# Will this change to a Trainium2 kernel pass its check?

The kernel runs 3 model parts in a row (pe, gru, lumina) on the 8 cores of one Trainium2 chip. It is written with Tile and Bass and kept as a source tree under src/, which a build step joins into one file. The check builds it, runs it in the instruction-level simulator with the race detector on, and compares the outputs with a reference. The source before the change passes.

## The change

~~~diff
--- a/src/common/banks.py
+++ b/src/common/banks.py
@@ -39,6 +39,7 @@
     ("l_score", (0, 1, 2), "l_att", "l_att", ()),
     ("l_max", (3, 4, 6), "l_att", "l_att", ()),
     ("l_out", (3, 4, 5), "l_att", "l_att", ("l_max",)),
+    ("l_turn", (0, 1), "l_att", "l_att", ("l_score",)),
     ("l_row", (7, 2), "l_att", "l_att", ("l_score",)),
     ("warm_att", (7,), "l_att", "l_att", ("l_row",)),
     ("early", (7,), "l_att", "l_att", ("l_row", "warm_att")),
--- a/src/common/softmax.py
+++ b/src/common/softmax.py
@@ -42,18 +42,9 @@
     k.act.after(*probs_free)
     ring.read[u] = (k.act, k.act.mark(nc.scalar.activation(out=probs, in_=ps, func=ACT.Exp, scale=scale)))
     return ring.read[u][1]
-def value_unit(k, out, values, probs, probs_mark, first, last):
-    k.pe.after(k.act, probs_mark)
-    return k.pe.mark(k.nc.tensor.matmul(out, lhsT=values, rhs=probs, start=first, stop=last))
 def weigh_unit(k, out, values, probs, mark, first, last):
     k.pe.after(k.act, mark)
     for t in range(out.shape[1]):
         inst = k.nc.tensor.matmul(out[:, t], lhsT=probs[:, t * P : (t + 1) * P], rhs=values, start=first and t == 0, stop=last, skip_group_check=True)
     return inst
-def halves(odd):
-    return (slice(64, 128), slice(0, 64)) if odd else (slice(0, 64), slice(64, 128))
-def log(k, out, sums):
-    return k.nc.scalar.activation(out=out, in_=sums, func=ACT.Ln)
-def inverse(k, out, logs):
-    return k.nc.scalar.activation(out=out, in_=logs, func=ACT.Exp, scale=-1.0)
 
--- a/src/lumina/attention.py
+++ b/src/lumina/attention.py
@@ -1,10 +1,11 @@
 from src.common import banks, softmax
 from src.common.names import ACT, AXIS, P
 from src.lumina.config import HEADS, SCALE, TILES, TOKENS
-BANKS_MAX, BANKS_ROW, BANKS_SCORE, BANKS_OUT = (banks.of(n) for n in ("l_max", "l_row", "l_score", "l_out"))
-def run(k, turns, v, beside, idle, spare):
+BANKS_MAX, BANKS_ROW, BANKS_SCORE, BANKS_OUT, BANKS_TURN = (banks.of(n) for n in ("l_max", "l_row", "l_score", "l_out", "l_turn"))
+EACH = 65
+def run(k, turns, v, beside, spare):
     nc, sb = k.nc, k.sb
-    maxima, rows, probs, done = {}, {}, {}, {}
+    maxima, rows, probs, divided = {}, {}, {}, {}
     turns[2].hold(k.pe)
     for h in range(HEADS):
         ps = sb.bank(BANKS_MAX[h])
@@ -35,22 +36,22 @@
     for h in range(HEADS):
         k.pe.after(k.dve, spared if h == HEADS - 1 else maxima[h])
         beside(h)
+        out = sb.bank(BANKS_OUT[h])[:, 0 : TILES * EACH].rearrange("p (t e) -> p t e", e=EACH)
         for t in range(TILES):
-            done[h] = softmax.value_unit(k, sb.bank(BANKS_OUT[h])[:, 0:TOKENS], sb.l_va[:, t, h], sb.l_PT[:, h, t], probs[h], t == 0, t == TILES - 1)
-    idle()
+            inst = softmax.weigh_unit(k, out, sb.l_va[:, t, h, 0:EACH], sb.l_PT[:, h, t], probs[h], t == 0, t == TILES - 1)
+        k.dve.after(k.pe, k.pe.mark(inst))
+        rec = sb.l_rec[:, h]
+        k.dve.chain(nc.vector.reciprocal(rec, out[:, :, 64]))
+        divided[h] = k.dve.mark(nc.vector.tensor_mul(sb.l_mixt[:, :, 64 * h : 64 * h + 64], out[:, :, 0:64], rec.unsqueeze(2).broadcast_to([P, TILES, 64])))
     mixed = {}
-    for group in ((0, 1), (2,)):
-        slot = group[0] // 2
-        for h in group:
-            mine, sums = softmax.halves(h == 1)
-            k.act.after(k.pe, done[h])
-            inst = softmax.log(k, sb.l_lnr[mine, slot], sb.bank(BANKS_OUT[h])[sums, 0:TOKENS])
-        k.act.chain(inst)
-        rows = slice(0, 64 * len(group))
-        k.dve.after(k.act, k.act.mark(softmax.inverse(k, sb.l_rl[rows, slot], sb.l_lnr[rows, slot])))
-        for h in group:
-            mine = softmax.halves(h == 1)[0]
-            k.dve.after(k.pe, done[h])
-            mixed[h] = k.dve.mark(nc.vector.tensor_mul(sb.l_mix[mine, h // 2], sb.bank(BANKS_OUT[h])[mine, 0:TOKENS], sb.l_rl[mine, slot]))
+    for slot, (heads, line, copy) in enumerate((((0, 1), k.act, nc.scalar.copy), ((2,), k.dve, nc.vector.tensor_copy))):
+        rows, cols = slice(0, 64 * len(heads)), slice(64 * heads[0], 64 * heads[-1] + 64)
+        ps = sb.bank_bf(BANKS_TURN[slot])[rows, 0:TOKENS]
+        k.pe.after(k.dve, divided[heads[-1]])
+        for t in range(TILES):
+            inst = nc.tensor.transpose(ps[:, t * P : (t + 1) * P], sb.l_mixt[:, t, cols], sb.k_ident[:, :])
+        line.after(k.pe, k.pe.mark(inst))
+        mark = line.mark(copy(sb.l_mix[rows, slot], ps))
+        mixed |= {h: (line, mark) for h in heads}
     return mixed
 
--- a/src/lumina/enter.py
+++ b/src/lumina/enter.py
@@ -50,6 +50,6 @@
     k.pool.after(k.pool, k.pool.n)
     nc.gpsimd.memset(sb.l_qa[64:128, :, :], 0.0)
     k.pool.chain(nc.gpsimd.memset(sb.l_ka[64:128, :, :], 1.0))
-    k.pool.chain(nc.gpsimd.memset(sb.l_va[:, :, :, :], 1.0))
+    k.pool.chain(nc.gpsimd.memset(sb.l_va[:, :, :, 64:65], 1.0))
     return k.pool.mark(nc.gpsimd.memset(sb.l_w_o[64:128, 1], 0.0))
 
--- a/src/lumina/layer.py
+++ b/src/lumina/layer.py
@@ -20,8 +20,7 @@
     def make(self):
         self.mark = self.turn()
 def weigh_heads(k, turns, v, early, spare):
-    mixed = attention.run(k, turns, v, early.seed, early.make, spare)
-    early.keep()
+    mixed = attention.run(k, turns, v, early.seed, spare)
     output.partials(k, mixed)
     return mixed
 def middle(k, x, idle, fill):
--- a/src/lumina/output.py
+++ b/src/lumina/output.py
@@ -13,7 +13,7 @@
         if m >= 4 and chunk == 0:
             k.pe.after(*spreads[m - 4])
         for h in ((0, 1), (2,))[chunk]:
-            k.pe.after(k.dve, mixed[h])
+            k.pe.after(*mixed[h])
         w = sb.l_w_o[:, chunk, m * P : (m + 1) * P]
         return nc.tensor.matmul(banks_of(m), lhsT=w, rhs=sb.l_mix[:, chunk], start=chunk == 0, stop=chunk == 1)
     for m in range(4):
--- a/src/lumina/plan.py
+++ b/src/lumina/plan.py
@@ -45,10 +45,10 @@
     ("l_t2", V0 + 29184, (P, 3, 256), BF, "l_qkv", "l_qkv"),
     ("l_qa", W_DN + 19456, (P, 3, 256), BF, "gru", "l_att"),
     ("l_ka", W_DN + 20992, (P, 3, 256), BF, "gru", "l_att"),
-    ("l_va", W_DN + 22528, (P, 2, 3, 128), BF, "gru", "l_att"),
+    ("l_va", W_DN + 22528, (P, 2, 3, 66), BF, "gru", "l_att"),
     ("l_PT", V0 + 35328, (P, 3, 2, 256), BF, "l_att", "l_att"),
-    ("l_lnr", V0 + 38400, (P, 2, 256), F32, "l_att", "l_att"),
-    ("l_rl", V0 + 40448, (P, 2, 256), F32, "l_att", "l_att"),
+    ("l_mixt", V0 + 38400, (P, 2, 192), BF, "l_att", "l_att"),
+    ("l_rec", V0 + 40448, (P, 3, 2), F32, "l_att", "l_att"),
     ("l_m2", V0 + 42496, (P, 6), BF, "l_att", "l_att"),
     ("l_mix", V0 + 42528, (P, 2, 256), BF, "l_in", "l_wo"),
     ("l_send", V0 + 43552, (P, 8, 12, 32), BF, "l_wo", "l_down"),
--- a/src/lumina/project.py
+++ b/src/lumina/project.py
@@ -45,10 +45,7 @@
     nc, sb = k.nc, k.sb
     ps = sb.bank(BANKS_V[t])[:, 0:192]
     k.act.after(k.pe, mark)
-    for head in range(3):
-        at = 64 * (head % 2)
-        inst = nc.scalar.copy(sb.l_va[:, t, head, at : at + 64], ps[:, 64 * head : 64 * head + 64])
-    return k.act.mark(inst)
+    return k.act.mark(nc.scalar.copy(sb.l_va[:, t, :, 0:64], ps.rearrange("p (h f) -> p h f", f=64)))
 def turn(k, i, mark):
     return rope.add(k, mark, BANKS[i], TOKENS, k.sb.l_t1[:, i], k.sb.l_t2[:, i], packs(k)[i][1])
 def angled(k, i, normed):
--- a/src/schedule.py
+++ b/src/schedule.py
@@ -45,11 +45,13 @@
         early, shifted, early_rows = gru.Early(k, g), [], []
         k.pe.after(k.pool, blanked)
         mixed = lumina.weigh_heads(k, turns, v, early, lambda: mlp.output_chunk(k, y, 7, seventh.ps, seventh.mark))
-        sixth = mlp.LateChunk(k, 6, banks.of("down_late"), [(k.dve, mixed[2])])
+        sixth = mlp.LateChunk(k, 6, banks.of("down_late"), [mixed[2]])
         def send_early():
             free = (k.act, k.act.n), (k.dve, k.dve.n)
+            early.make()
+            early.keep()
+            sixth.some(8)
             mark = early.rows()
-            sixth.some(16)
             shifted.append(mlp_of_lumina.shift_columns(k, free))
             k.pe.after(*mark)
             early_rows.append(mark)
~~~

## Review

The diff adds the bank set l_turn (0, 1) to src/common/banks.py, with l_score as the only allowed predecessor named in its entry. Which banks do the neighbours of that entry hold, over which stages, and what does the last field of an entry mean?

~~~text
$ cat -n src/common/banks.py | sed -n '1,80p'
1	from src.common.stages import STAGES
2	ROWS = (
3	    ("tile", (0, 1), "start", "qkv", ()),
4	    ("q", (2,), "start", "qkv", ()),
5	    ("k", (3,), "start", "qkv", ()),
6	    ("pair", (4, 5), "start", "qkv", ()),
7	    ("v", (6,), "start", "qkv", ()),
8	    ("spare", (7,), "start", "qkv", ()),
9	    ("max", (0, 1, 2), "att", "att", ()),
10	    ("max_first", (1, 2, 3, 4), "att", "att", ("max",)),
11	    ("score", (3, 4, 5), "att", "att", ("max_first",)),
12	    ("out", (6, 7), "att", "att", ()),
13	    ("own", (1, 2), "att", "att", ("max", "max_first")),
14	    ("wo0", (0,), "att", "att", ("max",)),
15	    ("norm0", (1, 2), "att", "att", ("max", "max_first", "own")),
16	    ("wo1", (0,), "wo", "wo", ()),
17	    ("norm1", (1, 2), "wo", "wo", ()),
18	    ("up0", (3, 4, 0, 1), "wo", "up", ("wo1", "norm1")),
19	    ("wo2", (5,), "wo", "wo", ()),
20	    ("norm2", (6, 7), "wo", "wo", ()),
21	    ("up", (2, 5, 6, 7), "up", "up", ()),
22	    ("down", (0, 1, 2, 3), "down", "down", ()),
23	    ("rows0", (4, 7), "gru_out", "gru_out", ()),
24	    ("gate_rx", (0, 1), "gru", "gru", ()),
25	    ("gate_z", (2, 3), "gru", "gru", ()),
26	    ("gate_h", (4,), "gru", "gru", ()),
27	    ("state", (5, 6), "down", "gru", ()),
28	    ("warm_gru", (7,), "gru", "gru", ()),
29	    ("shift", (7, 3), "gru", "gru", ("gate_z", "warm_gru")),
30	    ("angles", (1,), "gru", "gru", ("gate_rx",)),
31	    ("late", (1, 3), "gru", "gru_out", ("gate_rx", "gate_z", "shift", "angles")),
32	    ("norm_x", (0, 2), "gru_out", "l_in", ()),
33	    ("rows1_late", (5,), "gru_out", "l_in", ()),
34	    ("down_last", (5,), "l_in", "l_qkv", ("rows1_late",)),
35	    ("warm_in", (3,), "l_in", "l_in", ()),
36	    ("pack", (0, 1, 2), "l_qkv", "l_qkv", ()),
37	    ("mean", (3, 4), "l_qkv", "l_qkv", ()),
38	    ("l_v", (6, 7), "l_qkv", "l_qkv", ()),
39	    ("l_score", (0, 1, 2), "l_att", "l_att", ()),
40	    ("l_max", (3, 4, 6), "l_att", "l_att", ()),
41	    ("l_out", (3, 4, 5), "l_att", "l_att", ("l_max",)),
42	    ("l_row", (7, 2), "l_att", "l_att", ("l_score",)),
43	    ("warm_att", (7,), "l_att", "l_att", ("l_row",)),
44	    ("early", (7,), "l_att", "l_att", ("l_row", "warm_att")),
45	    ("part", (0, 1, 2, 6), "l_wo", "l_wo", ()),
46	    ("sum", (7, 0), "l_wo", "l_wo", ("part",)),
47	    ("rows1_early", (3,), "l_wo", "l_wo", ()),
48	    ("l_norm", (3, 4), "l_wo", "l_wo", ("rows1_early",)),
49	    ("down_late", (5,), "l_wo", "l_wo", ()),
50	    ("shift2", (6,), "l_wo", "l_wo", ("part",)),
51	    ("warm_wo2", (6,), "l_wo", "l_wo", ("part", "shift2")),
52	    ("rows0_late", (7,), "l_wo", "l_wo", ("sum",)),
53	    ("gate", (0, 2, 3, 5), "l_ff", "l_ff", ()),
54	    ("gated", (1, 6, 4, 7), "l_ff", "l_ff", ()),
55	    ("part2", (0, 1, 2, 6), "l_down", "l_down", ()),
56	    ("sum2", (3, 4, 2, 6), "l_down", "l_down", ("part2",)),
57	    ("rows2", (5, 7, 0, 1), "l_down", "l_down", ("part2",)),
58	)
59	def checked(rows):
60	    stage, table = STAGES.index, {}
61	    for i, (name, banks, first, last, _) in enumerate(rows):
62	        for other, others, a, b, _ in rows[:i]:
63	            meet = stage(first) <= stage(b) and stage(a) <= stage(last) and set(banks) & set(others)
64	            assert not meet or other in rows[i][4], (other, name)
65	        table[name] = banks
66	    return table
67	TABLE = checked(ROWS)
68	def of(name):
69	    banks = TABLE[name]
70	    return banks[0] if len(banks) == 1 else banks
~~~

Banks 0 and 1 of l_turn meet l_score (line 39), which is listed, and part (0, 1, 2, 6) lies in the next stage, l_wo; the last field lists permitted overlaps in checked, lines 59-66. From the diff's hunk in src/lumina/attention.py: what precedes each PE write and which engines read the scores, row maxima and banks 3, 4, 5?

~~~text
$ cat -n src/lumina/attention.py | sed -n '1,60p'
1	from src.common import banks, softmax
2	from src.common.names import ACT, AXIS, P
3	from src.lumina.config import HEADS, SCALE, TILES, TOKENS
4	BANKS_MAX, BANKS_ROW, BANKS_SCORE, BANKS_OUT = (banks.of(n) for n in ("l_max", "l_row", "l_score", "l_out"))
5	def run(k, turns, v, beside, idle, spare):
6	    nc, sb = k.nc, k.sb
7	    maxima, rows, probs, done = {}, {}, {}, {}
8	    turns[2].hold(k.pe)
9	    for h in range(HEADS):
10	        ps = sb.bank(BANKS_MAX[h])
11	        for t in range(TILES):
12	            inst = nc.tensor.matmul(ps[:, t * TOKENS : (t + 1) * TOKENS], lhsT=sb.l_qa[:, h, t * P : (t + 1) * P], rhs=sb.l_ka[:, h], start=True, stop=True)
13	        k.dve.after(k.pe, k.pe.mark(inst))
14	        maxima[h] = k.dve.mark(nc.vector.reduce_max(out=sb.l_m2[:, 2 * h : 2 * h + 2], in_=ps.rearrange("p (t n) -> p t n", t=TILES), axis=AXIS.X))
15	    ring = softmax.Pass(BANKS_ROW)
16	    def row(h):
17	        copier = (k.act, k.act, k.dve)[h]
18	        rows[h] = copier, softmax.max_rows(k, sb.l_m2[:, 2 * h : 2 * h + 2], maxima[h], TILES, ring, sb.l_qa[64:65, h], copier)
19	    def score(h):
20	        ps = sb.bank(BANKS_SCORE[h])
21	        k.pe.after(*rows[h])
22	        for t in range(TILES):
23	            inst = nc.tensor.matmul(ps[:, t * TOKENS : (t + 1) * TOKENS], lhsT=sb.l_ka[:, h, t * P : (t + 1) * P], rhs=sb.l_qa[:, h], start=True, stop=True)
24	        k.act.after(k.pe, k.pe.mark(inst))
25	        probs[h] = k.act.mark(nc.scalar.activation(out=sb.l_PT[:, h].rearrange("p t n -> p (t n)"), in_=ps, func=ACT.Exp, scale=SCALE))
26	    k.pe.after(k.act, v)
27	    row(0)
28	    row(1)
29	    score(0)
30	    row(2)
31	    spare()
32	    spared = k.dve.n
33	    score(1)
34	    score(2)
35	    for h in range(HEADS):
36	        k.pe.after(k.dve, spared if h == HEADS - 1 else maxima[h])
37	        beside(h)
38	        for t in range(TILES):
39	            done[h] = softmax.value_unit(k, sb.bank(BANKS_OUT[h])[:, 0:TOKENS], sb.l_va[:, t, h], sb.l_PT[:, h, t], probs[h], t == 0, t == TILES - 1)
40	    idle()
41	    mixed = {}
42	    for group in ((0, 1), (2,)):
43	        slot = group[0] // 2
44	        for h in group:
45	            mine, sums = softmax.halves(h == 1)
46	            k.act.after(k.pe, done[h])
47	            inst = softmax.log(k, sb.l_lnr[mine, slot], sb.bank(BANKS_OUT[h])[sums, 0:TOKENS])
48	        k.act.chain(inst)
49	        rows = slice(0, 64 * len(group))
50	        k.dve.after(k.act, k.act.mark(softmax.inverse(k, sb.l_rl[rows, slot], sb.l_lnr[rows, slot])))
51	        for h in group:
52	            mine = softmax.halves(h == 1)[0]
53	            k.dve.after(k.pe, done[h])
54	            mixed[h] = k.dve.mark(nc.vector.tensor_mul(sb.l_mix[mine, h // 2], sb.bank(BANKS_OUT[h])[mine, 0:TOKENS], sb.l_rl[mine, slot]))
55	    return mixed
~~~

The diff makes output.py wait with the pair mixed[h] instead of a DVE mark. From the hunk at line 13: which banks do the partial products write, in what order, and which waits stand before the first write to banks 0 and 1?

~~~text
$ cat -n src/lumina/output.py | sed -n '1,60p'
1	from src.common import banks, consts, norm
2	from src.common.names import P
3	from src.common.warm import warm
4	from src.lumina import mod, reduce
5	from src.lumina.config import EPS, GATE_A, KC, OWN, PARTS, TOKENS, WIDTH
6	BANKS, BANKS_SUM, BANKS_NORM, BANK_SPARE = (banks.of(n) for n in ("part", "sum", "l_norm", "warm_wo2"))
7	def partials(k, mixed):
8	    nc, sb = k.nc, k.sb
9	    spreads, banks_of = [], lambda m: sb.bank(BANKS[m % 4])[:, 0:TOKENS]
10	    for i in range(2):
11	        k.stream.wait(k.pe, f"l_w_o{i}")
12	    def product(m, chunk):
13	        if m >= 4 and chunk == 0:
14	            k.pe.after(*spreads[m - 4])
15	        for h in ((0, 1), (2,))[chunk]:
16	            k.pe.after(k.dve, mixed[h])
17	        w = sb.l_w_o[:, chunk, m * P : (m + 1) * P]
18	        return nc.tensor.matmul(banks_of(m), lhsT=w, rhs=sb.l_mix[:, chunk], start=chunk == 0, stop=chunk == 1)
19	    for m in range(4):
20	        product(m, 0)
21	    for m in range(KC):
22	        if m >= 4:
23	            product(m, 0)
24	        mark = k.pe.mark(product(m, 1))
25	        spreads.append(reduce.spread(k, m, banks_of(m), mark))
26	        reduce.send(k, "att", spreads, "nall")
27	def finish(k, x_mark, idle, fill):
28	    nc, sb = k.nc, k.sb
29	    idle()
30	    parts = []
31	    k.dve.after(k.dve, x_mark)
32	    for part, chunks in enumerate(PARTS):
33	        x2 = sb.l_x2[:, chunks]
34	        reduce.gated(k, "att", part, BANKS_SUM[part], GATE_A, x2)
35	        rounded = k.dve.mark(nc.vector.tensor_add(sb.l_x2b[:, chunks], x2, sb.l_xT[:, chunks]))
36	        x2_mark = k.dve.mark(nc.vector.tensor_add(x2, x2, sb.l_xT[:, chunks]))
37	        parts += [(sb.l_x2b[:, m], k.dve, rounded) for m in range(chunks.start, chunks.stop)]
38	    total = norm.sums(k, parts, BANKS_NORM[0], OWN)
39	    def gather(part, mark):
40	        chunks = PARTS[part]
41	        k.pool.after(k.dve, mark)
42	        k.x.gather(f"h2{'ab'[part]}", sb.l_h2all[:, :, chunks].rearrange("p r c t -> p r (c t)"), sb.l_h2[:, chunks].rearrange("p c t -> p (c t)"), (k.pool, "att1"))
43	    steps = norm.split_norm(
44	        k, x2_mark, sb.l_x2[:, :, :], total, sb.l_c[:, :, :], sb.l_sq2[:, :, :], sb.l_rstd[:, 1], sb.l_rstd[:, 0], KC, OWN, WIDTH,
45	        consts.eps(k, EPS), BANKS_NORM, sb.l_h2[:, :, :], sb.l_g2[:, :], PARTS, gather,
46	    )
47	    next(steps)
48	    warm(k, BANK_SPARE, 3)
49	    k.pool.after(k.act, norm.finish(steps))
50	    k.x.gather("root", sb.l_rsall[:, :, :], sb.l_rstd[:, 0])
51	    fill()
52	    return x2_mark
~~~

Hazard A opens: product(1, 0) writes bank 1 after waiting for heads 0 and 1 only, while the new DVE copy of head 2 reads bank 1. Hazard B: early.make and early.keep move into send_early. Hazard C: l_mix rows 64 to 127 of slot 1. Where are bank, bank_bf, after, mark and l_mix defined or used?

~~~text
$ grep -rnE 'def (bank|bank_bf|after|mark|chain|hold|wait)\b|l_mix|l_rec|send_early|weigh_unit|k_ident|banks\.of\("(early|warm_att|rows1_early)|class Early' src
src/pe/norm.py:37:        inst = nc.tensor.transpose(ps[:, c], sb.pe_hn[:, t % 4, c:1024:KC], sb.k_ident[:, :])
src/pe/output.py:17:            nc.tensor.transpose(ps[:, c % 4, 0:P], sb.pe_xo[:, 0, c * P : (c + 1) * P], sb.k_ident[:, :])
src/pe/output.py:18:            inst = nc.tensor.transpose(ps[:, c % 4, P:OWN], sb.pe_xo[:, 1, c * P : (c + 1) * P], sb.k_ident[:, 0:32])
src/pe/mlp.py:99:            k.nc.tensor.transpose(self.a[:, m * P : (m + 1) * P], sb.pe_y0[:, m, 0:P], sb.k_ident[:, :])
src/pe/mlp.py:100:            inst = k.nc.tensor.transpose(self.b[:, m * P : (m + 1) * P], sb.pe_y0[:, m, P:OWN], sb.k_ident[:, :])
src/pe/mlp.py:113:        nc.tensor.transpose(a[:, at], sb.pe_y0[:, m, 0:P], sb.k_ident[:, :])
src/pe/mlp.py:114:        inst = nc.tensor.transpose(b[:, at], sb.pe_y0[:, m, P:OWN], sb.k_ident[:, :])
src/pe/attention.py:61:def hold(k, s, job):
src/pe/attention.py:73:        inst = softmax.weigh_unit(k, out, sb.pe_va[:, u, h, 0:EACH], probs[:, u, 0:n], s.scored[job, t], u == 0, u == TILES - 1)
src/pe/attention.py:89:        inst = k.nc.tensor.transpose(turned(k, j, t), sb.pe_mixt[:, t], sb.k_ident[:, :])
src/gru/output.py:13:            k.nc.tensor.matmul(chunk[m], lhsT=sb.k_ident[:, :], rhs=rhs, start=m % self.each == 0, stop=False, skip_group_check=True)
src/gru/output.py:41:        inst = k.nc.tensor.transpose(ps[:, m * P : (m + 1) * P], x[:, m], k.sb.k_ident[:, :])
src/gru/layer.py:36:class Early:
src/gru/layer.py:38:        self.k, self.g, self.part = k, g, output.Output(k, 0, 2, (banks.of("early"),))
src/gru/layer.py:49:        return k.act, output.rows(k, k.sb.g_yT[:, :, :], (k.act, self.kept), banks.of("rows1_early"), k.sb.g_y1[:, 0], k.act)
src/gru/state.py:30:    keep_turned(k, g, 0, turn_part(k, k.sb.g_hb, k.sb.k_ident, 0, True, True))
src/gru/state.py:36:    turn_part(k, sb.g_zhb, sb.k_ident, parity, True, False)
src/schedule.py:49:        def send_early():
src/schedule.py:59:        x2 = lumina.middle(k, x, send_early, sixth.some)
src/common/warm.py:4:        k.nc.tensor.matmul(k.sb.bank(bank), lhsT=k.sb.k_ident[:, :], rhs=rhs, start=True, stop=True)
src/common/arena.py:31:    def bank(self, first, count=1):
src/common/arena.py:33:    def bank_bf(self, first, count=1):
src/common/lines.py:7:    def mark(self, inst):
src/common/lines.py:11:    def chain(self, inst):
src/common/lines.py:15:    def after(self, line, value):
src/common/stream.py:25:    def wait(self, line, key):
src/common/consts.py:19:    sb.k_ident, sb.k_turn, sb.k_head, sb.k_ones = (sb.k_mats[:, i] for i in range(4))
src/common/rope.py:22:                inst = nc.tensor.transpose(ps[:, (4 * i + t) * P : (4 * i + t + 1) * P], src, sb.k_ident[:, :])
src/common/rope.py:32:    def hold(self, line):
src/common/rope.py:44:    nc.tensor.matmul(ps, lhsT=sb.k_ident[:, :], rhs=t1, start=True, stop=False)
src/common/vectors.py:54:    k.act.after(k.pe, k.pe.mark(nc.tensor.transpose(ps, sb.v_rows[0:n, :], sb.k_ident[0:n, 0:n])))
src/common/softmax.py:48:def weigh_unit(k, out, values, probs, mark, first, last):
src/lumina/reduce.py:17:            dst = k.sb.l_recv[:, :, :].rearrange("p r (m t) -> p r m t", t=OWN)[:, :, chunks].rearrange("p r m t -> p r (m t)")
src/lumina/reduce.py:26:        inst = k.nc.tensor.matmul(ps, lhsT=k.sb.k_ident[:, :], rhs=k.sb.l_recv[:, r, cols], start=(r == 0), stop=(r == 7))
src/lumina/output.py:18:        return nc.tensor.matmul(banks_of(m), lhsT=w, rhs=sb.l_mix[:, chunk], start=chunk == 0, stop=chunk == 1)
src/lumina/mlp.py:90:            inst = nc.tensor.transpose(ps[:, i * P : (i + 1) * P], y, sb.k_ident[:, :])
src/lumina/plan.py:38:    ("l_recv", V0, (P, 8, 384), BF, "l_in", "l_down"),
src/lumina/plan.py:53:    ("l_mix", V0 + 42528, (P, 2, 256), BF, "l_in", "l_wo"),
src/lumina/enter.py:46:    return k.pool.mark(k.nc.gpsimd.memset(k.sb.l_mix[64:128, 1], 0.0))
src/lumina/attention.py:54:            mixed[h] = k.dve.mark(nc.vector.tensor_mul(sb.l_mix[mine, h // 2], sb.bank(BANKS_OUT[h])[mine, 0:TOKENS], sb.l_rl[mine, slot]))
~~~

output.py lines 15-18 show waits for the heads of its own chunk before each product: heads 0 and 1 for chunk 0, head 2 for chunk 1. Hazard B comes from the schedule hunk: what runs between weigh_heads and send_early?

~~~text
$ cat -n src/schedule.py | sed -n '20,90p'
20	    with passage(k, "all", [row[0] for row in sb.rows], (y0, y1), (y0_last, *y2)):
21	        y, entry, angles = pe.run(k)
22	        angles.spread(k)
23	        ones, folded, y0_rows = enter.blank(k), fold.Fold(k), mlp.RowsOf(k, y, banks.of("rows0"))
24	        weights = lumina.Late(k)
25	        g, late = gru.run(k, entry, weights.beside, folded, angles.make)
26	        x, free = enter.norm_and_send(k, g, late, lambda: y0_rows.turn(range(3)))
27	        weights.behind()
28	        folded.scale()
29	        folded.weights()
30	        last = rows_of(k, sb.l_xT[:, 0:6], (k.dve, x), banks.of("rows1_late"), sb.g_y1[:, 1], k.act)
31	        y0_rows.turn(range(3, 6))
32	        wide, narrow = y0_rows.copy(slice(0, 768))
33	        for line, mark in free:
34	            k.pe.after(line, mark)
35	        project.seed(k, folded, (0,))
36	        seventh = mlp.LateChunk(k, 7, banks.of("down_last"), [(k.act, last)])
37	        seventh.some(20)
38	        k.pe.after(k.act, narrow)
39	        project.seed(k, folded, (1,))
40	        blanked = enter.blank_rows(k)
41	        k.x.arrived(k.pool, "nall")
42	        wide_rows, narrow_rows = (0, sb.pe_y0n[:, 0, 0:768], (k.act, wide)), (8, sb.pe_y0n[0:32, 1, 0:768], (k.act, narrow))
43	        k.x.to_first([y0.pieces(k, wide_rows, narrow_rows), y1.pieces(k, (4, sb.g_y1[0:32, 1], (k.act, last)))])
44	        turns, v = project.run(k, folded, angles.mark, ones, seventh.some)
45	        early, shifted, early_rows = gru.Early(k, g), [], []
46	        k.pe.after(k.pool, blanked)
47	        mixed = lumina.weigh_heads(k, turns, v, early, lambda: mlp.output_chunk(k, y, 7, seventh.ps, seventh.mark))
48	        sixth = mlp.LateChunk(k, 6, banks.of("down_late"), [(k.dve, mixed[2])])
49	        def send_early():
50	            free = (k.act, k.act.n), (k.dve, k.dve.n)
51	            mark = early.rows()
52	            sixth.some(16)
53	            shifted.append(mlp_of_lumina.shift_columns(k, free))
54	            k.pe.after(*mark)
55	            early_rows.append(mark)
56	        def send_rows(part, rows, *ready):
57	            k.x.to_first([y2[part].pieces(k, (0, rows, *ready))])
58	            y2[part].sent(k)
59	        x2 = lumina.middle(k, x, send_early, sixth.some)
60	        mlp.output_chunk(k, y, 6, sixth.ps, sixth.mark)
61	        wide, narrow = mlp.late_rows(k, y, banks.of("rows0_late"))
62	        last_rows = (0, sb.pe_y0n[:, 0, 768:1024], (k.act, wide)), (8, sb.pe_y0n[0:32, 1, 768:1024], (k.act, narrow))
63	        k.x.to_first([y0_last.pieces(k, *last_rows), y1.pieces(k, (0, sb.g_y1[0:64, 0], *early_rows))])
64	        y0_last.sent(k)
65	        warm(k, banks.of("warm_wo2"), 10)
66	        tables.use(k, tables.SILU)
67	        for out in (y0, y1):
68	            out.arrived(k, k.sp)
69	        k.x.arrived(k.sp, "h2b")
70	        mlp_of_lumina.run(k, x2, shifted[0], (k.act, narrow), send_rows)
71	        k.x.departed(k.pool, k.x.so_far())
72	    y0.store(k, k.outs[0], slice(0, 768), (k.nc.sync,) * 2)
73	    y1.store(k, k.outs[1])
74	    with passage(k, "wide", (), (y0_last,)):
75	        y0_last.arrived(k, k.sp)
76	    y0_last.store(k, k.outs[0], slice(768, 1024))
77	    with passage(k, "first", (), y2[:1]):
78	        y2[0].arrived(k, k.sp)
79	    y2[0].store(k, k.outs[2], slice(0, 768))
80	    with passage(k, "last", (), y2[1:]):
81	        y2[1].arrived(k, k.sp)
82	    y2[1].store(k, k.outs[2], slice(768, 1536), (k.nc.sync, k.nc.scalar))
~~~

The grep placed after and mark in src/common/lines.py and the l_mix clear of rows 64 to 127, slot 1, at src/lumina/enter.py:46; schedule.py:59 hands send_early to lumina.middle, after the products. Hazard A: does after attach an order to the engine for one mark, and may it drop or merge a wait?

~~~text
$ cat -n src/common/lines.py | sed -n '1,50p'
1	class Line:
2	    def __init__(self, tc, engine, name):
3	        self.e, self.name = engine, name
4	        self.sem = tc.alloc_semaphore(f"line_{name}")
5	        self.n = 0
6	        self.seen = {}
7	    def mark(self, inst):
8	        inst.then_inc(self.sem, 1)
9	        self.n += 1
10	        return self.n
11	    def chain(self, inst):
12	        value = self.mark(inst)
13	        self.after(self, value)
14	        return value
15	    def after(self, line, value):
16	        if value and self.seen.get(line.name, 0) < value:
17	            self.e.wait_ge(line.sem, value)
18	            self.seen[line.name] = value
19	class Batch:
20	    def __init__(self, tc, name):
21	        self.name, self.sem, self.n = name, tc.alloc_semaphore(f"batch_{name}"), 0
22	    def load(self, engine, out, in_):
23	        engine.dma_start(out=out, in_=in_).then_inc(self.sem, 16)
24	        self.n += 16
25	        return self
26	    def done(self, line):
27	        if line.seen.get(self.name, 0) < self.n:
28	            line.e.wait_ge(self.sem, self.n)
29	            line.seen[self.name] = self.n
~~~

The grep placed bank and bank_bf in src/common/arena.py at lines 31 and 33. Hazard A: do they return raw views of fixed PSUM addresses, or tiles for which a library would insert an order between the copy and the product, and do both views share bytes?

~~~text
$ cat -n src/common/arena.py | sed -n '1,60p'
1	from src.common.names import BF, F32, P
2	from src.common.stages import STAGES
3	FIRST, END = 16512, 229344
4	BANK = 512
5	WIDTH = {BF: 2, F32: 4}
6	def row_bytes(shape, dtype):
7	    n = WIDTH[dtype]
8	    for d in shape[1:]:
9	        n *= d
10	    return n
11	def clash(a, b):
12	    (_, at_a, shape_a, type_a, from_a, to_a), (_, at_b, shape_b, type_b, from_b, to_b) = a, b
13	    bytes_meet = at_a < at_b + row_bytes(shape_b, type_b) and at_b < at_a + row_bytes(shape_a, type_a)
14	    stage = STAGES.index
15	    return bytes_meet and stage(from_a) <= stage(to_b) and stage(from_b) <= stage(to_a)
16	class Arena:
17	    def __init__(self, nc, rows):
18	        self.rows = list(rows)
19	        for i, a in enumerate(self.rows):
20	            assert a[1] % 32 == 0 and FIRST + a[1] + row_bytes(a[2], a[3]) <= END, a
21	            for b in self.rows[:i]:
22	                assert not clash(a, b), (a, b)
23	        self._whole = {}
24	        for name, at, shape, dtype, _, _ in self.rows:
25	            self._whole[name] = nc.alloc_sbuf_tensor_at(name, list(shape), dtype, offset=FIRST + at)
26	            setattr(self, name, self._whole[name])
27	        self._psum = nc.alloc_psum_tensor("psum_banks", [P, 8 * BANK], F32)
28	    def whole(self, names):
29	        shapes = {name: shape for name, _, shape, _, _, _ in self.rows}
30	        return [*(self._whole[n][tuple(slice(None) for _ in shapes[n])] for n in names), self._psum[:, :]]
31	    def bank(self, first, count=1):
32	        return self._psum[:, first * BANK : (first + count) * BANK]
33	    def bank_bf(self, first, count=1):
34	        return self.bank(first, count).bitcast(BF)
~~~

Hazard B: the grep showed gru.Early at src/gru/layer.py:36 with output on the set named early. Which waits do seed, make, keep and rows contain, and which bank do the seed products keep open until they are copied?

~~~text
$ cat -n src/gru/layer.py | sed -n '1,60p'
1	from src.common import banks, tables
2	from src.common.lines import Batch
3	from src.common.warm import warm
4	from src.gru import load, output, state, steps
5	def prefetch(k, between):
6	    up, first = k.up_done, load.input_weights(k)
7	    between = [(key, [(out, in_)]) for key, out, in_ in between]
8	    for items, mark in ((first[:3], k.wo_done), (first[3:], up[0]), (load.recurrent_weights(k), up[3]), (between, up[7]), (load.output_weights(k), up[7])):
9	        for key, parts in items:
10	            k.stream.pieces(key, parts, [(k.pe, mark), (k.pool, k.x2_moved), (k.dve, k.x2_read)])
11	def small_loads(k, free):
12	    batch = Batch(k.tc, "gru_small")
13	    for line, mark in free:
14	        k.pool.after(line, mark)
15	    load.small(k, batch)
16	    return batch
17	class Entry:
18	    def __init__(self, k, small):
19	        self.k, self.g, self.small, self.blank = k, steps.Steps(), small, state.blank(k)
20	    def chunk(self, c, mark):
21	        if c == 0:
22	            state.first(self.k, self.g, self.small, self.blank)
23	        self.last = mark
24	def run(k, entry, start, fold, angles):
25	    g, late = entry.g, output.Output(k, 2, 1, banks.of("late"))
26	    def seed():
27	        k.pe.after(k.act, fold.rows)
28	        warm(k, banks.of("warm_gru"), 2)
29	        late.seed()
30	    def beside(parts):
31	        return lambda: [part() for part in parts]
32	    fills = {3: (fold.scale, fold.scale), 4: (fold.scale, fold.scale), 5: (fold.scale, fold.keep_shift)}
33	    steps.run(k, g, entry.last, {0: start, 4: beside((angles, fold.shift)), 5: seed}, fills)
34	    tables.use(k, tables.ATTENTION)
35	    return g, late
36	class Early:
37	    def __init__(self, k, g):
38	        self.k, self.g, self.part = k, g, output.Output(k, 0, 2, (banks.of("early"),))
39	    def seed(self, i):
40	        self.part.seed((i,))
41	    def make(self):
42	        self.made = self.part.add(self.g, 0)
43	    def keep(self):
44	        k = self.k
45	        k.act.after(k.pe, self.made)
46	        self.kept = k.act.mark(k.nc.scalar.copy(k.sb.g_yT[:, :, :], self.part.banks[0]))
47	    def rows(self):
48	        k = self.k
49	        return k.act, output.rows(k, k.sb.g_yT[:, :, :], (k.act, self.kept), banks.of("rows1_early"), k.sb.g_y1[:, 0], k.act)
~~~

Hazards A and B both need the code after attention: reduce.spread and reduce.send are called from output.py lines 25-26. Which engines wait or read in spread?

~~~text
$ cat -n src/lumina/reduce.py | sed -n '1,60p'
1	from src.common.names import P
2	from src.lumina import mod
3	from src.lumina.config import OWN, PARTS
4	def count(part):
5	    return PARTS[part].stop - PARTS[part].start
6	def spread(k, m, ps, mark):
7	    dst, src = k.sb.l_send[:, :, m], ps.rearrange("p (s t) -> p s t", t=OWN)
8	    line, copy = ((k.act, k.nc.scalar.copy), (k.dve, k.nc.vector.tensor_copy))[m % 2]
9	    line.after(k.pe, mark)
10	    k.x.departed(line, k.send_free)
11	    return line, line.mark(copy(dst, src))
12	def send(k, key, spreads, behind):
13	    for i, chunks in enumerate(PARTS):
14	        if len(spreads) == chunks.stop:
15	            for line, mark in spreads[-2:]:
16	                k.pool.after(line, mark)
17	            dst = k.sb.l_recv[:, :, :].rearrange("p r (m t) -> p r m t", t=OWN)[:, :, chunks].rearrange("p r m t -> p r (m t)")
18	            k.x.scatter(f"{key}{i}", dst, k.sb.l_send[:, :, chunks].rearrange("p s m t -> p s (m t)"), (k.pool, behind))
19	def total(k, key, part, bank):
20	    k.x.arrived(k.pe, f"{key}{part}")
21	    return sums(k, PARTS[part], bank)
22	def sums(k, chunks, bank):
23	    cols, n = slice(chunks.start * OWN, chunks.stop * OWN), (chunks.stop - chunks.start) * OWN
24	    ps = k.sb.bank(bank)[:, 0:n]
25	    for r in range(8):
26	        inst = k.nc.tensor.matmul(ps, lhsT=k.sb.k_ident[:, :], rhs=k.sb.l_recv[:, r, cols], start=(r == 0), stop=(r == 7))
27	    return ps.rearrange("p (m t) -> p m t", t=OWN), k.pe.mark(inst)
28	def gated(k, key, part, bank, which, out):
29	    sums, mark = total(k, key, part, bank)
30	    gate = mod.vector(k, which, PARTS[part].start, count(part)).unsqueeze(2).broadcast_to([P, count(part), OWN])
31	    k.dve.after(k.pe, mark)
32	    return k.dve.chain(k.nc.vector.tensor_mul(out, sums, gate))
~~~

Line.after only adds wait_ge on the named mark, and arena.py lines 27-34 give both PSUM views raw bytes of one tensor; spread puts its wait for the product's mark on ACT or DVE, and none on PE. Hazard A now rests on the detector: does it cover PSUM?

~~~text
$ grep -rnE '[Rr]ace[_ ]?[Dd]etect|data race|happens.before|vector.clock' lib/concourse
(library or docs, not printed)
~~~

seed and make of Early target the set early, bank 7; send_early runs before reduce.total writes bank 7. For hazard B and the chunk split of sixth: where are LateChunk.some, its mark and Stream.wait defined or used?

~~~text
$ grep -rnE 'class LateChunk|def some|def wait|self\.(mark|left|steps|todo|ready|free|at)\b|\bidle\(|\bfill\(|wait_ge|range_select|early|tc\.(tile|barrier|alloc)|TileContext' src
src/pe/first.py:31:        for load in (self.loads.qkv, self.loads.early):
src/pe/first.py:39:        project.fold_gain(self.k, self.fold, self.loads.qkv, self.loads.early)
src/pe/first.py:127:    s.early(k, 2)
src/pe/first.py:133:    s.early(k, 2)
src/pe/first.py:138:    s.early(k, 1)
src/pe/first.py:141:    s.early(k, 1)
src/pe/first.py:143:    s.early(k, 2)
src/pe/output.py:24:            self.mark = k.dve.mark(nc.vector.tensor_tensor(out=sb.pe_x2e[:, rows], in0=ps, in1=bias, op=ALU.add))
src/pe/output.py:55:        self.mark = k.dve.mark(nc.vector.tensor_add(self.x, self.c, self.x))
src/pe/output.py:56:        self.line.after(k.dve, self.mark)
src/pe/output.py:59:        self.norm.sums(self.mark, self.rounded, vectors.col(self.k, "pe_g_m", 0, KC))
src/pe/layer.py:12:        self.early, self.late, self.consts, self.qkv = (Batch(tc, n) for n in ("early", "late", "consts", "qkv"))
src/pe/layer.py:18:    behind = {4: lambda: vectors.load_early(k, loads.early), 5: lambda: load.angles(k, first, slice(0, 4))}
src/pe/layer.py:73:    lumina_layer.prefetch_early(k)
src/pe/mlp.py:27:    act, early = {}, [(part, *out) for part in range(4) for out in first_outs(k, part)]
src/pe/mlp.py:28:    def take_early():
src/pe/mlp.py:29:        part, j, out = early.pop(0)
src/pe/mlp.py:33:        take_early()
src/pe/mlp.py:42:        if early:
src/pe/mlp.py:43:            take_early()
src/pe/mlp.py:76:class LateChunk:
src/pe/mlp.py:78:        self.k, self.free, self.next = k, free, 0
src/pe/mlp.py:80:    def some(self, count=HC):
src/pe/mlp.py:84:            for pair in self.free:
src/pe/mlp.py:90:            self.mark = k.pe.mark(inst)
src/pe/project.py:27:def fold_gain(k, f, weights, early):
src/pe/project.py:29:    early.done(k.dve)
src/pe/attention.py:17:        self.score_ring, self.early_ring = softmax.Pass(BANKS_SCORE), softmax.Pass(BANKS_EARLY)
src/pe/attention.py:27:    def early(self, k, count):
src/pe/attention.py:30:def max_units(k, s, job, early):
src/pe/attention.py:38:        ring = ((s.early_ring if early else s.narrow), (s.wide if s.score_ring.count else s.wide_first))[i]
src/pe/attention.py:117:    k.pe.after(*s.early_ring.read[s.early_ring.count - 1])
src/gru/layer.py:38:        self.k, self.g, self.part = k, g, output.Output(k, 0, 2, (banks.of("early"),))
src/gru/layer.py:49:        return k.act, output.rows(k, k.sb.g_yT[:, :, :], (k.act, self.kept), banks.of("rows1_early"), k.sb.g_y1[:, 0], k.act)
src/schedule.py:45:        early, shifted, early_rows = gru.Early(k, g), [], []
src/schedule.py:47:        mixed = lumina.weigh_heads(k, turns, v, early, lambda: mlp.output_chunk(k, y, 7, seventh.ps, seventh.mark))
src/schedule.py:49:        def send_early():
src/schedule.py:51:            mark = early.rows()
src/schedule.py:55:            early_rows.append(mark)
src/schedule.py:59:        x2 = lumina.middle(k, x, send_early, sixth.some)
(87 lines in all)
~~~

The grep showed LateChunk.some at src/pe/mlp.py:80 with only a few lines of its body; for Stream.wait those lines showed nothing, so hazard B stays open in part. Hazard A: what does the detector's stub say about whether PSUM counts?

~~~text
$ cat -n lib/concourse/race_detector.pyi | sed -n '108,180p'
(library or docs, not printed)
~~~

Lines 108-180 of the stub did not say whether PSUM counts, so that stays likely. Hazard A fires on the lines read: no wait for mixed[2] precedes product(1, 0). Hazard B stays open for LateChunk.some and Stream.wait. Does the check report the bank 1 conflict?

## Verdict

1. The change puts two transposed results in l_turn: heads 0 and 1 in bank 0, copied by ACT, head 2 in bank 1, copied by DVE. Before, DVE read the outputs in banks 3, 4, 5, away from the partial products in part = (0, 1, 2, 6).
2. Transposes over the scores: divided[h] follows the value products, which wait for probs[h], so ACT has read banks 0 and 1. Closed.
3. Bank 0: product(0, 0) waits for mixed[0], the ACT copy of that bank. Closed.
4. Bank 1: output.py lines 19-20 issue product(0..3, 0) first. product(1, 0) writes bank 1, columns 0 to 255, after waiting for mixed[0] and mixed[1], both the ACT mark. mixed[2], the DVE copy that reads bank 1, is waited for first at product(0, 1), later on PE. The ACT copy does not wait for that DVE copy. arena.py lines 27-34 give raw views of one tensor, and Line.after adds one wait, so these helpers order nothing more. The banks.py check compares stages, bank sets and the listed names, not the order of instructions.
5. l_mix rows 64 to 127 of slot 1 keep the clear at enter.py:46. Closed.
6. Moving Early into send_early: bank 7 is copied by keep, in source before reduce.gated, but LateChunk.some and Stream.wait were not read. Open, weighed lower.
7. Step 4 weighs most: an unordered DVE read and PE write of bank 1, likely reported as a data race.

Forecast: data race.

## The check

~~~text
tile_stack_pe_gru_lumina.py: 47 modules, 2401 lines
E   concourse.bass_interp.WorkerRaceCondition: Worker process crashed during simulation: 1 (exit code 1), 2 (exit code 1), 3 (exit code 1), 4 (exit code 1), 5 (exit code 1), 6 (exit code 1), 7 (exit code 1), 8 (exit code 1)
E   Worker 1 raised bass_rust.PsumBankConflict: PSUM bank conflict (core 0): DVE READ(psum_banks) and the earlier PE WRITE(psum_banks) both use PSUM bank 1, partitions 0-31, and nothing orders them: the earlier instruction is PE instruction #2599 and engine DVE is only synchronized with PE instructions through #2597. Two engines may not access one 2048-byte PSUM bank within the same 32-partition quadrant at the same time, reads included and whether or not their bytes overlap (here partitions 0-127 on PE and 0-63 on DVE): the bank is one single-ported RAM per partition and the hardware does not arbitrate. On trn2 the NEFF runs to completion and NRT reports TRAINIUM_NC_ERROR_TYPE_PSUM_COLLISION (NRT_EXEC_COMPLETED_WITH_ERR, code 1004), a colliding read can return corrupted data and a colliding Activation or DVE write is mostly dropped; measured for every pairing of a PE write, an Activation read or write and a DVE read or write in one block, clean across quadrants and across banks. Order the two with a semaphore wait, or put them on different banks. (neuron-cc's scheduler fences such p
E   Prior Instruction I-5217 :  PE Matmult out=[dt.float32@psum_banks_set+512:[[4096, 128], [1, 256]]] in=[dt.bfloat16@timed_kernel/l_mix_221_set:[[512, 128], [1, 256]], dt.bfloat16@timed_kernel/l_w_o_176_set+128:[[3072, 128], [1, 128]]] start_tensor_calc=True stop_tensor_calc=False tile_size=(128, 128) tile_position=(0, 0)  layer=timed_kernel
E   Current Instruction I-5212 : DVE TensorCopy wait:S[line_pe]>=317 out=[dt.bfloat16@timed_kernel/l_mix_221_set+256:[[512, 64], [1, 256]]] in=[dt.bfloat16@psum_banks_set+1024:[[8192, 64], [1, 256]]]  update:S[line_dve]++1 layer=timed_kernel
E   Prior WRITE AP: PhysicalAccessPattern(ap=[[4096, 128], [1, 256]], offset=512, dtype=dt.float32, dynamic_ap_info=None, memref='psum_banks', memsetref='psum_banks_set', shape_register=None, bass_ap=None)
E   Current READ AP: PhysicalAccessPattern(ap=[[8192, 64], [1, 256]], offset=1024, dtype=dt.bfloat16, dynamic_ap_info=None, memref='psum_banks', memsetref='psum_banks_set', shape_register=None, bass_ap=None)
E   Prior Instruction Traceback:
E     File "test_sim_stack_pe_gru_lumina.py", line 1161, in test_tile_stack_pe_gru_lumina
E       _rtest()
E     File "test_sim_stack_pe_gru_lumina.py", line 867, in test_tile_stack_pe_gru_lumina
E       _ret = tile_stack_pe_gru_lumina_kernel(tc, ins, outs)
E     File "src/main.py:35, in tile_stack_pe_gru_lumina_kernel
E       schedule__run(k)
E     File "src/schedule.py:15, in schedule__run
E       schedule__stages(k)
E     File "src/schedule.py:47, in schedule__stages
E       mixed = lumina_layer__weigh_heads(k, turns, v, early, lambda: pe_mlp__output_chunk(k, y, 7, seventh.ps, seventh.mark))
E     File "src/lumina/layer.py:24, in lumina_layer__weigh_heads
E       lumina_output__partials(k, mixed)
E     File "src/lumina/output.py:20, in lumina_output__partials
E       product(m, 0)
E     File "src/lumina/output.py:18, in product
E       return nc.tensor.matmul(banks_of(m), lhsT=w, rhs=sb.l_mix[:, chunk], start=chunk == 0, stop=chunk == 1)
E   Current Instruction Traceback:
E     File "test_sim_stack_pe_gru_lumina.py", line 1161, in test_tile_stack_pe_gru_lumina
E       _rtest()
E     File "test_sim_stack_pe_gru_lumina.py", line 867, in test_tile_stack_pe_gru_lumina
E       _ret = tile_stack_pe_gru_lumina_kernel(tc, ins, outs)
E     File "src/main.py:35, in tile_stack_pe_gru_lumina_kernel
E       schedule__run(k)
E     File "src/schedule.py:15, in schedule__run
E       schedule__stages(k)
E     File "src/schedule.py:47, in schedule__stages
E       mixed = lumina_layer__weigh_heads(k, turns, v, early, lambda: pe_mlp__output_chunk(k, y, 7, seventh.ps, seventh.mark))
E     File "src/lumina/layer.py:23, in lumina_layer__weigh_heads
E       mixed = lumina_attention__run(k, turns, v, early.seed, spare)
E     File "src/lumina/attention.py:54, in lumina_attention__run
E       mark = line.mark(copy(sb.l_mix[rows, slot], ps))
E   (The other workers' errors are in this exception's `raised`, and on stderr.)
1 failed
~~~

## Finding the cause

The output confirms hazard A: the PE product into bank 1 and the DVE copy of head 2 from bank 1 have no order. Bank 3 holds the values of head 0, which DVE divides before the transposes start. Does the kernel pass once the head 2 transposes use bank 3 instead?

The message names DVE TensorCopy I-5212, attention.py:54, reading PSUM bank 1, and PE Matmult I-5217, output.py:18 called from line 20, writing the same bank. The change gave l_turn the banks (0, 1), so the transposed head 2 lies in bank 1, and part = (0, 1, 2, 6) puts product(1, 0) there too. That product waits for mixed[0] and mixed[1], which are now one ACT mark; mixed[2], the DVE mark of the copy, is waited for first at product(0, 1). PE can thus write bank 1 before or during the copy. Bank 3 is free of the partial products. Its earlier reader in attention is DVE, in maxima[0] and divided[0], and the transposes of head 2 wait for divided[2], later on the same DVE queue.

~~~diff
--- a/src/common/banks.py
+++ b/src/common/banks.py
@@ -39,7 +39,7 @@
     ("l_score", (0, 1, 2), "l_att", "l_att", ()),
     ("l_max", (3, 4, 6), "l_att", "l_att", ()),
     ("l_out", (3, 4, 5), "l_att", "l_att", ("l_max",)),
-    ("l_turn", (0, 1), "l_att", "l_att", ("l_score",)),
+    ("l_turn", (0, 3), "l_att", "l_att", ("l_score", "l_max", "l_out")),
     ("l_row", (7, 2), "l_att", "l_att", ("l_score",)),
     ("warm_att", (7,), "l_att", "l_att", ("l_row",)),
     ("early", (7,), "l_att", "l_att", ("l_row", "warm_att")),
~~~

The bank 1 conflict should go away and the check likely passes. A later bank 3 user, rows1_early, is issued after products that wait for mixed[2]. The remaining risk is the moved Early work in bank 7 and the split of the sixth chunk, which were not read in full.

~~~text
tile_stack_pe_gru_lumina.py: 47 modules, 2401 lines
Relative error of output 0 in the simulator: 2.944e-03
Relative error of output 1 in the simulator: 4.072e-03
Relative error of output 2 in the simulator: 4.547e-03
1 passed
~~~

## Why

The change put the transposed head 2 in bank 1 through l_turn (0, 1), from where DVE copies it into l_mix. In src/lumina/output.py, product(1, 0) writes bank 1 too and waits for mixed[0] and mixed[1], both the ACT mark of the copy from bank 0. The wait for mixed[2], the mark of the DVE copy, first comes at product(0, 1). The check raised PsumBankConflict on bank 1 between that PE product and the DVE copy. With only the l_turn entry changed, to banks (0, 3), the check passed. In these runs, the kernel failed when a chunk 0 product wrote the bank that DVE read for head 2 of l_mix, with no wait for that read before it, and held when those products and that read used different banks.

Read before the verdict: src/common/banks.py:1-80, src/lumina/attention.py:1-60, src/lumina/output.py:1-60, src/schedule.py:20-90, src/common/lines.py:1-50, src/common/arena.py:1-60, src/gru/layer.py:1-60, src/lumina/reduce.py:1-60, lib/concourse/race_detector.pyi:108-180.
